# Will this change to a Trainium2 kernel pass its check?

The kernel runs 3 model parts in a row (nemotron, olmoe, olmo) on the 8 cores of one Trainium2 chip. It is written with Tile and Bass and kept as a source tree under src/, which a build step joins into one file. The check builds it, runs it in the instruction-level simulator with the race detector on, and compares the outputs with a reference. The source before the change passes.

## The change

~~~diff
--- a/src/common/rope.py
+++ b/src/common/rope.py
@@ -1,16 +1,16 @@
 from src.common.types import ALU
-def load_rows(nc, dst, cos, sin):
-    half = cos.shape[1]
+def load_rows(queue, dst, cos, sin):
     for i, src in enumerate((cos, sin)):
-        for j in range(2):
-            nc.scalar.dma_start(out=dst[:, i, j * half : (j + 1) * half], in_=src)
+        queue.dma_start(out=dst[:, i, :], in_=src)
 def tables(nc, arena, consts, cos_sin, cs, half):
     bank = arena.bank(name="tables")
     at = 0
     for rows in cs:
         t = rows.shape[0]
         for i in range(2):
-            nc.tensor.matmul(bank[0 : 2 * half, i * 256 + at : i * 256 + at + t], lhsT=rows[:, i, :], rhs=consts.ident[0:t, 0:t], start=True, stop=True)
+            for j in range(2):
+                out = bank[j * half : (j + 1) * half, i * 256 + at : i * 256 + at + t]
+                nc.tensor.matmul(out, lhsT=rows[:, i, :], rhs=consts.ident[0:t, 0:t], start=True, stop=True)
         at += t
     if 2 * half < 128:
         nc.vector.memset(cos_sin[:, 0, :], 1.0)
--- a/src/common/vectors.py
+++ b/src/common/vectors.py
@@ -1,10 +1,10 @@
 from src.common.transpose import to_columns
 from src.common.types import BF
-def load(kit, rows, vectors):
+def load(queue, rows, vectors):
     at = 0
     for v in vectors:
         n = v.shape[0] // 128
-        kit.nc.scalar.dma_start(out=rows[at : at + n, :], in_=v.rearrange("(j p) -> j p", p=128))
+        queue.dma_start(out=rows[at : at + n, :], in_=v.rearrange("(j p) -> j p", p=128))
         at += n
     return at
 def columns(kit, rows, count, gain, gain_b=None):
--- a/src/nemotron/plan.py
+++ b/src/nemotron/plan.py
@@ -14,8 +14,8 @@
         "n_rows": ((128,), BF, s, s),
         "n_gain": ((54,), F32, s, s + 3),
         "n_gain_b": ((54,), BF, s, s + 3),
-        "n_cs0": ((2, 64), BF, s, s),
-        "n_cs1": ((2, 64), BF, s, s),
+        "n_cs0": ((2, 32), BF, s, s),
+        "n_cs1": ((2, 32), BF, s, s),
         "n_cos_sin": ((2, T), BF, s, s + 2),
         "n_bn0": ((6, 6), F32, s, s),
         "n_bn1": ((6, 6), F32, s, s),
--- a/src/nemotron/start.py
+++ b/src/nemotron/start.py
@@ -5,7 +5,7 @@
 from src.nemotron.config import BLOCKS, HALF, T, TILES
 def gains(kit, st):
     rows = kit.arena.place("n_rows")
-    n = vectors.load(kit, rows, [kit.ins["nemotron_" + name] for name in ("g_a", "b_a", "g_m", "b_m")])
+    n = vectors.load(kit.nc.scalar, rows, [kit.ins["nemotron_" + name] for name in ("g_a", "b_a", "g_m", "b_m")])
     st.gain, st.gain_b = kit.arena.place("n_gain"), kit.arena.place("n_gain_b")
     vectors.columns(kit, rows, n, st.gain, st.gain_b)
 def load(kit, st):
@@ -14,10 +14,11 @@
     st.own = [kit.arena.place(f"n_own{i}") for i in range(2)]
     for i, (t0, n) in enumerate(TILES):
         nc.sync.dma_start(out=st.x[i][0:n, :], in_=x[t0 : t0 + n, :])
-        nc.scalar.dma_start(out=st.own[i][0:n, :], in_=x[t0 : t0 + n, bass.ds(kit.pid * 384, 384)])
+    for i, (t0, n) in enumerate(TILES):
+        nc.sync.dma_start(out=st.own[i][0:n, :], in_=x[t0 : t0 + n, bass.ds(kit.pid * 384, 384)])
     cs = [kit.arena.place(f"n_cs{i}") for i in range(2)]
     for i, (t0, n) in enumerate(TILES):
-        rope.load_rows(nc, cs[i][0:n], kit.ins["nemotron_cos"][t0 : t0 + n, :], kit.ins["nemotron_sin"][t0 : t0 + n, :])
+        rope.load_rows(nc.scalar, cs[i][0:n], kit.ins["nemotron_cos"][t0 : t0 + n, :], kit.ins["nemotron_sin"][t0 : t0 + n, :])
     st.cs = [cs[i][0:n] for i, (_, n) in enumerate(TILES)]
 def turn(kit, st):
     nc = kit.nc
--- a/src/olmo/start.py
+++ b/src/olmo/start.py
@@ -1,16 +1,18 @@
 from src.common import vectors
 from src.common.types import ALU, BF
 from src.olmo.config import CHUNK, HALF, PAIRS
-def set_up(kit, st):
+def load(kit, st):
     nc, a, ins = kit.nc, kit.arena, kit.ins
-    rows = a.place("o_rows")
-    n = vectors.load(kit, rows, [ins["olmo_" + name] for name in ("g_qn", "g_kn", "g_a2", "g_m2")])
+    st.rows = a.place("o_rows")
+    n = vectors.load(nc.sync, st.rows, [ins["olmo_" + name] for name in ("g_qn", "g_kn", "g_a2", "g_m2")])
     for i, name in enumerate(("cos", "sin")):
         for j in range(2):
-            nc.scalar.dma_start(out=rows[n + i : n + i + 1, j * HALF : (j + 1) * HALF], in_=ins["olmo_" + name][:, :])
-    st.gain = a.place("o_gain")
-    vectors.columns(kit, rows, n + 2, st.gain)
-    nc.vector.tensor_scalar(st.gain[0:HALF, 9:10], st.gain[0:HALF, 9:10], -1.0, None, op0=ALU.mult)
+            nc.sync.dma_start(out=st.rows[n + i : n + i + 1, j * HALF : (j + 1) * HALF], in_=ins["olmo_" + name][:, :])
+    st.count = n + 2
+def set_up(kit, st):
+    st.gain = kit.arena.place("o_gain")
+    vectors.columns(kit, st.rows, st.count, st.gain)
+    kit.nc.vector.tensor_scalar(st.gain[0:HALF, 9:10], st.gain[0:HALF, 9:10], -1.0, None, op0=ALU.mult)
 def keys(kit, st):
     nc, a = kit.nc, kit.arena
     for i in range(PAIRS // CHUNK):
--- a/src/olmoe/plan.py
+++ b/src/olmoe/plan.py
@@ -10,7 +10,7 @@
     return {
         "e_rows": ((128,), BF, s - 6, s - 6),
         "e_gain": ((22,), F32, s - 6, s + 3),
-        "e_cs": ((2, 128), BF, s - 6, s - 6),
+        "e_cs": ((2, 64), BF, s - 6, s - 6),
         "e_cos_sin": ((2, T), BF, s - 6, s + 2),
         "e_gates": ((EXPERTS,), BF, s - 6, s - 6),
         "e_diag": ((EXPERTS, T), BF, s - 6, s - 6),
--- a/src/olmoe/start.py
+++ b/src/olmoe/start.py
@@ -3,19 +3,19 @@
 from src.common.norms import rstd
 from src.common.types import ALU
 from src.olmoe.config import BLOCKS, D, EXPERTS, HALF, OWN, T
+def load(kit, st):
+    nc, a, ins = kit.nc, kit.arena, kit.ins
+    st.rows, st.cs, st.gates = a.place("e_rows"), a.place("e_cs"), a.place("e_gates")
+    st.count = vectors.load(nc.sync, st.rows, [ins["olmoe_" + name] for name in ("g_a", "g_qn", "g_kn", "g_m")])
+    rope.load_rows(nc.sync, st.cs[:], ins["olmoe_cos"][:, :], ins["olmoe_sin"][:, :])
+    nc.sync.dma_start(out=st.gates[:], in_=ins["olmoe_gates"][:, :])
 def set_up(kit, st):
-    nc, a, ins = kit.nc, kit.arena, kit.ins
-    rows = a.place("e_rows")
-    n = vectors.load(kit, rows, [ins["olmoe_" + name] for name in ("g_a", "g_qn", "g_kn", "g_m")])
-    st.gain = a.place("e_gain")
-    vectors.columns(kit, rows, n, st.gain)
-    cs, st.cos_sin = a.place("e_cs"), a.place("e_cos_sin")
-    rope.load_rows(nc, cs[:], ins["olmoe_cos"][:, :], ins["olmoe_sin"][:, :])
-    rope.tables(nc, a, kit.consts, st.cos_sin, [cs[:]], HALF)
-    gates, diag, st.gate_rows = a.place("e_gates"), a.place("e_diag"), a.place("e_gate_rows")
-    nc.scalar.dma_start(out=gates[:], in_=ins["olmoe_gates"][:, :])
+    nc, a = kit.nc, kit.arena
+    st.gain, st.cos_sin, st.gate_rows, diag = a.place("e_gain"), a.place("e_cos_sin"), a.place("e_gate_rows"), a.place("e_diag")
+    vectors.columns(kit, st.rows, st.count, st.gain)
+    rope.tables(nc, a, kit.consts, st.cos_sin, [st.cs[:]], HALF)
     for e in range(EXPERTS):
-        nc.gpsimd.tensor_scalar(diag[:, e, :], kit.consts.ident[:], gates[:, e : e + 1], None, op0=ALU.mult)
+        nc.gpsimd.tensor_scalar(diag[:, e, :], kit.consts.ident[:], st.gates[:, e : e + 1], None, op0=ALU.mult)
     bank = a.bank(name="gates")
     nc.tensor.matmul(bank[:], lhsT=kit.consts.ones[:], rhs=diag[:].rearrange("p e t -> p (e t)"), start=True, stop=True)
     nc.vector.tensor_copy(st.gate_rows[:].rearrange("p e t -> p (e t)"), bank[:])
--- a/src/schedule.py
+++ b/src/schedule.py
@@ -51,9 +51,11 @@
             stream.pump()
         n_start.run(kit, n)
         n_qkv.run(kit, n)
+        e_start.load(kit, e)
+        o_start.load(kit, o)
+        n_attend.run(kit, n)
         e_start.set_up(kit, e)
         o_start.set_up(kit, o)
-        n_attend.run(kit, n)
         n_out.run(kit, n)
         n_up.run(kit, n)
         n_down.run(kit, n)
~~~

## Review

The change narrows the cos and sin rows, splits a matmul, and moves loads to other queues and earlier places. How does src/schedule.py order the sections and number the steps that the plans refer to?

~~~text
$ cat -n src/schedule.py | sed -n '1,79p'
1	from types import SimpleNamespace
2	from concourse.mybir import EngineType
3	from src.common import consts
4	from src.common.arena import Arena
5	from src.common.kit import Kit
6	from src.common.section import Sections
7	from src.common.stream import SLOT, Stream
8	from src.common.types import BF
9	from src.nemotron import attend as n_attend
10	from src.nemotron import down as n_down
11	from src.nemotron import hand_over as n_hand_over
12	from src.nemotron import out as n_out
13	from src.nemotron import plan as n_plan
14	from src.nemotron import qkv as n_qkv
15	from src.nemotron import start as n_start
16	from src.nemotron import up as n_up
17	from src.olmo import finish as o_finish
18	from src.olmo import mix as o_mix
19	from src.olmo import mlp as o_mlp
20	from src.olmo import out as o_out
21	from src.olmo import plan as o_plan
22	from src.olmo import qkv as o_qkv
23	from src.olmo import scores as o_scores
24	from src.olmo import start as o_start
25	from src.olmoe import attend as e_attend
26	from src.olmoe import experts as e_experts
27	from src.olmoe import hand_over as e_hand_over
28	from src.olmoe import out as e_out
29	from src.olmoe import plan as e_plan
30	from src.olmoe import qkv as e_qkv
31	from src.olmoe import start as e_start
32	SLOTS = 19
33	FIRST = {"nemotron": 0, "olmoe": 7, "olmo": 13}
34	def program(tc, ins, outs):
35	    nc = tc.nc
36	    plan = consts.tiles(0, 99) | n_plan.tiles(FIRST["nemotron"]) | e_plan.tiles(FIRST["olmoe"]) | o_plan.tiles(FIRST["olmo"])
37	    plan |= {"x_1": ((8, 576), BF, 6, 9), "x_2": ((8, 256), BF, 12, 17)}
38	    with (
39	        tc.tile_pool(name="arena", bufs=1) as pool,
40	        tc.psum_pool(name="psum", bufs=8) as psum,
41	        tc.manual_schedule(engines={EngineType.PE, EngineType.SP}),
42	    ):
43	        arena = Arena(tc, pool, psum, plan, SLOTS * SLOT * 2)
44	        stream = Stream(tc, pool, SLOTS)
45	        kit = Kit(tc, nc, ins, outs, arena, consts.Consts(nc, arena), stream, Sections(tc, stream), nc.partition_id())
46	        loads = n_plan.loads(ins) + e_plan.loads(ins)
47	        stream.plan(loads + o_plan.loads(ins), [name for name, _ in loads] + o_plan.freed())
48	        n, e, o = SimpleNamespace(), SimpleNamespace(), SimpleNamespace()
49	        n_start.load(kit, n)
50	        with kit.sections("fill"):
51	            stream.pump()
52	        n_start.run(kit, n)
53	        n_qkv.run(kit, n)
54	        e_start.set_up(kit, e)
55	        o_start.set_up(kit, o)
56	        n_attend.run(kit, n)
57	        n_out.run(kit, n)
58	        n_up.run(kit, n)
59	        n_down.run(kit, n)
60	        x_1 = arena.place("x_1")
61	        n_hand_over.run(kit, n, x_1[:])
62	        e_start.run(kit, e, x_1[:].rearrange("p r (m t) -> p (r m) t", m=3))
63	        n_hand_over.store(kit, x_1[:])
64	        e_qkv.run(kit, e)
65	        e_attend.run(kit, e)
66	        e_out.run(kit, e)
67	        e_experts.run(kit, e)
68	        o_start.keys(kit, o)
69	        x_2 = arena.place("x_2")
70	        e_hand_over.run(kit, e, x_2[:])
71	        e_hand_over.store(kit, x_2[:])
72	        x = x_2[:].rearrange("p r (m t) -> p (r m) t", m=2)[:, :, 0:48]
73	        o.x = x_2
74	        o_qkv.run(kit, o, x)
75	        o_scores.run(kit, o)
76	        o_mix.run(kit, o)
77	        o_out.run(kit, o)
78	        o_mlp.run(kit, o, x)
79	        o_finish.run(kit, o)
~~~

src/schedule.py imports Arena from src/common/arena.py. How does the arena place named tiles and rotate banks, and does placement depend on call order?

~~~text
$ cat -n src/common/arena.py | sed -n '1,32p'
1	from src.common.types import BF, F32, size_of
2	BANK = 2048
3	BANKS = 8
4	class Arena:
5	    def __init__(self, tc, pool, psum, tiles, fixed):
6	        self.tc, self.pool, self.psum, self.tiles = tc, pool, psum, tiles
7	        self.at, self.top = lay_out(tiles, fixed)
8	    def place(self, name, parts=128):
9	        free, dtype, _, _ = self.tiles[name]
10	        return self.pool.tile([parts, *free], dtype, name=name, tag=name, bufs=1, offset=self.at[name])
11	    def bank(self, dtype=F32, name="bank"):
12	        return self.psum.tile([128, BANK // size_of(dtype)], dtype, name=name, tag="bank")
13	def bytes_of(free, dtype):
14	    n = size_of(dtype)
15	    for f in free:
16	        n *= f
17	    return -(-n // 64) * 64
18	def lay_out(tiles, fixed):
19	    at, top, placed = {}, fixed, []
20	    order = sorted(tiles, key=lambda n: (-(tiles[n][3] - tiles[n][2]), -bytes_of(*tiles[n][:2])))
21	    for name in order:
22	        free, dtype, born, dies = tiles[name]
23	        size, spot = bytes_of(free, dtype), fixed
24	        rivals = sorted((at[o], at[o] + bytes_of(*tiles[o][:2])) for o in placed if tiles[o][2] <= dies and born <= tiles[o][3])
25	        for low, high in rivals:
26	            if spot + size <= low:
27	                break
28	            spot = max(spot, high)
29	        at[name] = spot
30	        placed.append(name)
31	        top = max(top, spot + size)
32	    return at, top
~~~

The arena lays tiles out by the lifetimes in the plans. Which lifetimes does src/nemotron/plan.py give the nemotron tiles?

~~~text
$ cat -n src/nemotron/plan.py | sed -n '1,70p'
1	from src.common.types import ALL, BF, F32
2	from src.common.weights import rows
3	from src.nemotron.config import BLOCKS, FF, HEADS, OWN, T, WIDE
4	def shards():
5	    cols = (None, ALL)
6	    spec = {"w_q": cols, "w_k": cols, "w_v": cols, "w_o": cols, "w_up": cols, "w_down": (ALL, None), "g_m": (ALL,), "b_m": (ALL,)}
7	    return {"nemotron_" + k: v for k, v in spec.items()}
8	def tiles(s):
9	    return {
10	        "n_x0": ((3072,), BF, s, s + 1),
11	        "n_x1": ((3072,), BF, s, s + 1),
12	        "n_own0": ((384,), BF, s, s + 3),
13	        "n_own1": ((384,), BF, s, s + 3),
14	        "n_rows": ((128,), BF, s, s),
15	        "n_gain": ((54,), F32, s, s + 3),
16	        "n_gain_b": ((54,), BF, s, s + 3),
17	        "n_cs0": ((2, 64), BF, s, s),
18	        "n_cs1": ((2, 64), BF, s, s),
19	        "n_cos_sin": ((2, T), BF, s, s + 2),
20	        "n_bn0": ((6, 6), F32, s, s),
21	        "n_bn1": ((6, 6), F32, s, s),
22	        "n_mv": ((2, 2), F32, s, s),
23	        "n_diag": ((2, 2, 128), F32, s, s),
24	        "n_stat_a": ((2, T), F32, s, s + 1),
25	        "n_xg": ((BLOCKS, WIDE), BF, s, s + 1),
26	        "n_cols_a": ((5, 2), F32, s + 1, s + 1),
27	        "n_cols_m": ((FF, 2), F32, s + 4, s + 4),
28	        "n_t1": ((5, T), F32, s + 1, s + 2),
29	        "n_qkv": ((5, T), BF, s + 1, s + 2),
30	        "n_v": ((2, 128), BF, s + 2, s + 2),
31	        "n_rot": ((4, T), BF, s + 2, s + 2),
32	        "n_tmp": ((4, T), BF, s + 2, s + 2),
33	        "n_s0": ((HEADS, 128), F32, s + 2, s + 2),
34	        "n_s1": ((HEADS, T), F32, s + 2, s + 2),
35	        "n_small0": ((9,), F32, s + 2, s + 2),
36	        "n_small1": ((9,), F32, s + 2, s + 2),
37	        "n_p0": ((HEADS, 128), BF, s + 2, s + 2),
38	        "n_p1": ((HEADS, T), BF, s + 2, s + 2),
39	        "n_pt0": ((HEADS, T), BF, s + 2, s + 2),
40	        "n_pt1": ((HEADS, 64), BF, s + 2, s + 2),
41	        "n_mix": ((HEADS, T), BF, s + 2, s + 3),
42	        "n_mixes": ((8, HEADS, T), BF, s + 2, s + 3),
43	        "n_x_mid": ((OWN, T), F32, s + 3, s + 6),
44	        "n_sq": ((OWN, T), F32, s + 3, s + 4),
45	        "n_send": ((OWN, WIDE), BF, s + 3, s + 4),
46	        "n_sums": ((2, T), F32, s + 3, s + 4),
47	        "n_all": ((8, OWN, WIDE), BF, s + 3, s + 4),
48	        "n_all_sums": ((2, T), F32, s + 3, s + 4),
49	        "n_stat_m": ((3, T), F32, s + 4, s + 4),
50	        "n_u1": ((FF, T), F32, s + 4, s + 5),
51	        "n_hid": ((FF, T), BF, s + 4, s + 5),
52	        "n_part": ((BLOCKS, T), BF, s + 5, s + 6),
53	        "n_parts": ((8, OWN, T), BF, s + 5, s + 6),
54	        "n_y": ((OWN, T), BF, s + 6, s + 7),
55	        "n_out": ((3072,), BF, s + 6, s + 8),
56	        "n_out1": ((3072,), BF, s + 6, s + 8),
57	    }
58	def loads(ins):
59	    w = {k: ins["nemotron_w_" + k] for k in ("q", "k", "v", "o", "up", "down")}
60	    out = []
61	    for i in range(4):
62	        out.append((f"n_qkv{i}", [rows(w[x], 6 * i, 6) for x in "qkv"]))
63	    for i in range(3):
64	        out.append((f"n_o{i}", [rows(w["o"], 8 * i, 8)]))
65	    for third in range(3):
66	        for i in range(3):
67	            out.append((f"n_up{third}{i}", [rows(w["up"], 8 * i, 8, third * 384, third * 384 + 384)]))
68	    for core in range(8):
69	        out.append((f"n_down{core}", [rows(w["down"], 0, 9, core * 384, core * 384 + 384)]))
70	    return out
~~~

Which lifetimes does src/olmoe/plan.py give e_rows, e_cs, e_gates and their neighbours?

~~~text
$ cat -n src/olmoe/plan.py | sed -n '1,63p'
1	from src.common.types import ALL, BF, F32
2	from src.common.weights import rows
3	from src.olmoe.config import BLOCKS, EXPERTS, FF, OWN, T
4	def shards():
5	    cols, first = (None, ALL), (ALL, None, None)
6	    spec = {"w_q": cols, "w_k": cols, "w_v": cols, "w_o": cols, "g_qn": (ALL,), "g_kn": (ALL,), "g_m": (ALL,), "gates": cols}
7	    spec |= {"w_gate": first, "w_up": first, "w_down": first}
8	    return {"olmoe_" + k: v for k, v in spec.items()}
9	def tiles(s):
10	    return {
11	        "e_rows": ((128,), BF, s - 6, s - 6),
12	        "e_gain": ((22,), F32, s - 6, s + 3),
13	        "e_cs": ((2, 128), BF, s - 6, s - 6),
14	        "e_cos_sin": ((2, T), BF, s - 6, s + 2),
15	        "e_gates": ((EXPERTS,), BF, s - 6, s - 6),
16	        "e_diag": ((EXPERTS, T), BF, s - 6, s - 6),
17	        "e_gate_rows": ((EXPERTS, T), F32, s - 6, s + 4),
18	        "e_xg": ((BLOCKS, T), BF, s, s + 1),
19	        "e_xsq": ((BLOCKS, T), BF, s, s),
20	        "e_r": ((T,), F32, s, s + 1),
21	        "e_own": ((OWN, T), BF, s, s + 3),
22	        "e_qkv": ((6, T), BF, s + 1, s + 2),
23	        "e_qsq": ((4, T), BF, s + 1, s + 2),
24	        "e_qsum": ((2, T), F32, s + 1, s + 2),
25	        "e_qsums": ((2, T), F32, s + 1, s + 2),
26	        "e_rqk": ((2, T), F32, s + 2, s + 2),
27	        "e_qg": ((4, T), BF, s + 2, s + 2),
28	        "e_tmp": ((4, T), BF, s + 2, s + 2),
29	        "e_rot": ((4, T), BF, s + 2, s + 2),
30	        "e_v": ((2, T), BF, s + 2, s + 2),
31	        "e_s": ((2, T), F32, s + 2, s + 2),
32	        "e_small": ((6,), F32, s + 2, s + 2),
33	        "e_p": ((2, T), BF, s + 2, s + 2),
34	        "e_pt": ((2, T), BF, s + 2, s + 2),
35	        "e_mix": ((2, T), BF, s + 2, s + 3),
36	        "e_mixes": ((8, 2 * T), BF, s + 2, s + 3),
37	        "e_x_mid": ((OWN, T), F32, s + 3, s + 5),
38	        "e_send": ((OWN, T), BF, s + 3, s + 4),
39	        "e_msq": ((OWN, T), BF, s + 3, s + 4),
40	        "e_msum": ((T,), F32, s + 3, s + 4),
41	        "e_all": ((8, OWN * T), BF, s + 3, s + 4),
42	        "e_msums": ((T,), F32, s + 3, s + 4),
43	        "e_rm": ((T,), F32, s + 4, s + 4),
44	        "e_rg": ((EXPERTS, T), F32, s + 4, s + 4),
45	        "e_act0": ((FF, T), F32, s + 4, s + 4),
46	        "e_act1": ((FF, T), F32, s + 4, s + 4),
47	        "e_upg0": ((FF, T), F32, s + 4, s + 4),
48	        "e_upg1": ((FF, T), F32, s + 4, s + 4),
49	        "e_hid0": ((FF, T), BF, s + 4, s + 4),
50	        "e_hid1": ((FF, T), BF, s + 4, s + 4),
51	        "e_part": ((BLOCKS, T), BF, s + 4, s + 5),
52	        "e_parts": ((8, OWN * T), BF, s + 4, s + 5),
53	        "e_y": ((OWN, T), BF, s + 5, s + 6),
54	        "e_out": ((2048,), BF, s + 5, s + 7),
55	    }
56	def loads(ins):
57	    w = {k: ins["olmoe_w_" + k] for k in ("q", "k", "v", "o", "gate", "up", "down")}
58	    out = [("e_" + x, [rows(w[x], 0, 16)]) for x in "qkvo"]
59	    for e in range(EXPERTS):
60	        for x in ("gate", "up"):
61	            out += [(f"e_{x}{e}{i}", [rows(w[x][e], 8 * i, 8)]) for i in range(2)]
62	        out += [(f"e_down{e}{i}", [rows(w["down"][e], 0, 4, c * 512, c * 512 + 512) for c in (2 * i, 2 * i + 1)]) for i in range(2)]
63	    return out
~~~

The files show that src/olmoe/plan.py, with s = 7 from src/schedule.py line 33, gives e_rows, e_cs, e_gates and e_diag lifetime 1 to 1, yet n_attend, with tiles of lifetime 2, now runs before their readers. Candidate hazards: shared bytes across n_attend, PE or queue order, narrower rows, partition offsets in matmuls. Which tiles does n_attend place?

~~~text
$ cat -n src/nemotron/attend.py | sed -n '1,61p'
1	from src.common import rope
2	from src.common.exchange import gather
3	from src.common.softmax import masked, softmax
4	from src.common.types import ALU, BF
5	from src.nemotron.config import HEADS, SCALE, T
6	def turn(kit, st):
7	    nc, a = kit.nc, kit.arena
8	    st.rot, tmp = a.place("n_rot"), a.place("n_tmp")
9	    for i in range(2):
10	        bank = a.bank(name="swap")
11	        nc.tensor.matmul(bank[:, 0 : 2 * T], lhsT=kit.consts.swap_32[:], rhs=st.qkv[:, 2 * i : 2 * i + 2, :], start=True, stop=True)
12	        pair = slice(2 * i, 2 * i + 2)
13	        swapped = bank[:, 0 : 2 * T].rearrange("p (a b) -> p a b", a=2)
14	        rope.rotate(nc, st.rot[:, pair, :], st.qkv[:, pair, :], swapped, st.cos_sin[:, 0, :], st.cos_sin[:, 1, :], tmp[:, pair, :])
15	    v = a.bank(BF, "v")
16	    st.v = a.place("n_v")
17	    nc.tensor.transpose(out=v[:, 0:128], in_=st.qkv[:, 4, 0:128], identity=kit.consts.ident[:])
18	    nc.tensor.transpose(out=v[0:64, 128:256], in_=st.qkv[:, 4, 128:192], identity=kit.consts.ident[:])
19	    nc.scalar.copy(st.v[:, 0, :], v[:, 0:128])
20	    nc.scalar.copy(st.v[0:64, 1, :], v[0:64, 128:256])
21	def scores(kit, st):
22	    nc, a = kit.nc, kit.arena
23	    k = st.rot[:, 3, :]
24	    b0, b1, b2 = (a.bank(name=f"score{i}") for i in range(3))
25	    for h in range(HEADS):
26	        nc.tensor.matmul(b0[:, h * 128 : h * 128 + 128], lhsT=st.rot[:, h, 0:128], rhs=k[:, 0:128], start=True, stop=True)
27	    for h in range(HEADS):
28	        out = b1[0:64, h * T : (h + 1) * T] if h < 2 else b2[0:64, 0:T]
29	        nc.tensor.matmul(out, lhsT=st.rot[:, h, 128:T], rhs=k, start=True, stop=True)
30	    s0, s1 = a.place("n_s0"), a.place("n_s1")
31	    masked(nc, s0[:], b0[:, 0 : 3 * 128].rearrange("p (h r) -> p h r", h=3), kit.consts.causal[:], SCALE)
32	    masked(nc, s1[0:64, 0:2, :], b1[0:64, 0 : 2 * T].rearrange("p (h r) -> p h r", h=2), kit.consts.causal_tail[0:64, :], SCALE)
33	    masked(nc, s1[0:64, 2:3, :], b2[0:64, 0:T].unsqueeze(1), kit.consts.causal_tail[0:64, :], SCALE)
34	    st.p0, st.p1 = a.place("n_p0"), a.place("n_p1")
35	    softmax(nc, st.p0[:], s0[:], a.place("n_small0")[:])
36	    softmax(nc, st.p1[0:64], s1[0:64], a.place("n_small1")[0:64])
37	def values(kit, st):
38	    nc, a, ident = kit.nc, kit.arena, kit.consts.ident
39	    t0, t1 = a.bank(BF, "pt0"), a.bank(BF, "pt1")
40	    for h in range(HEADS):
41	        nc.tensor.transpose(out=t0[:, h * T : h * T + 128], in_=st.p0[:, h, :], identity=ident[:])
42	        nc.tensor.transpose(out=t0[:, h * T + 128 : h * T + T], in_=st.p1[0:64, h, 0:128], identity=ident[0:64, 0:64])
43	        nc.tensor.transpose(out=t1[0:64, h * 64 : h * 64 + 64], in_=st.p1[0:64, h, 128:T], identity=ident[0:64, 0:64])
44	    pt0, pt1 = a.place("n_pt0"), a.place("n_pt1")
45	    nc.vector.tensor_copy(pt0[:].rearrange("p h t -> p (h t)"), t0[:, 0 : HEADS * T])
46	    nc.scalar.copy(pt1[0:64].rearrange("p h t -> p (h t)"), t1[0:64, 0 : HEADS * 64])
47	    mix = a.place("n_mix")
48	    for h in range(HEADS):
49	        out = a.bank(name="mix")
50	        nc.tensor.matmul(out[:, 0:T], lhsT=st.v[:, 0, :], rhs=pt0[:, h, :], start=True, stop=False, skip_group_check=True)
51	        nc.tensor.matmul(out[:, 128:T], lhsT=st.v[0:64, 1, :], rhs=pt1[0:64, h, :], start=False, stop=True, skip_group_check=True)
52	        if h % 2:
53	            nc.vector.tensor_copy(mix[:, h, :], out[:, 0:T])
54	        else:
55	            nc.scalar.copy(mix[:, h, :], out[:, 0:T])
56	    st.mixes = a.place("n_mixes")
57	    gather(kit.tc, st.mixes[:].rearrange("p r h t -> p r (h t)"), mix[:].rearrange("p h t -> p (h t)"))
58	def run(kit, st):
59	    turn(kit, st)
60	    scores(kit, st)
61	    values(kit, st)
~~~

Which constants share the arena, and with what sizes, so that offsets can be computed?

~~~text
$ cat -n src/common/consts.py | sed -n '1,36p'
1	from concourse.masks import make_causal_mask, make_identity
2	from src.common.types import BF, F32, MASKED
3	def tiles(first, last):
4	    return {
5	        "ident_f": ((128,), F32, first, last),
6	        "ident": ((128,), BF, first, last),
7	        "ones_f": ((128,), F32, first, last),
8	        "ones": ((128,), BF, first, last),
9	        "causal": ((128,), F32, first, last),
10	        "causal_tail": ((192,), F32, first, last),
11	        "eps": ((2,), F32, first, last),
12	        "swap_64": ((128,), BF, first, last),
13	        "swap_32": ((128,), BF, first, last),
14	    }
15	class Consts:
16	    def __init__(self, nc, arena):
17	        self.ident_f, self.ident = arena.place("ident_f"), arena.place("ident")
18	        self.ones_f, self.ones = arena.place("ones_f"), arena.place("ones")
19	        self.causal, self.causal_tail = arena.place("causal"), arena.place("causal_tail")
20	        self.swap_64, self.swap_32 = arena.place("swap_64"), arena.place("swap_32")
21	        eps = arena.place("eps")
22	        nc.vector.memset(eps[:, 0:1], 1e-05)
23	        nc.vector.memset(eps[:, 1:2], 1e-06)
24	        self.eps_5, self.eps_6 = eps[:, 0:1], eps[:, 1:2]
25	        make_identity(nc, self.ident_f[:])
26	        nc.vector.tensor_copy(self.ident[:], self.ident_f[:])
27	        nc.vector.memset(self.ones_f[:], 1.0)
28	        nc.vector.memset(self.ones[:], 1.0)
29	        make_causal_mask(nc, self.causal[:], mask_val=MASKED)
30	        nc.gpsimd.memset(self.causal_tail[:, 0:128], 0.0)
31	        nc.gpsimd.tensor_copy(self.causal_tail[0:64, 128:192], self.causal[0:64, 0:64])
32	        for swap, n in ((self.swap_64, 64), (self.swap_32, 32)):
33	            nc.vector.tensor_copy(swap[:, 0:n], self.ident[:, n : 2 * n])
34	            nc.vector.tensor_copy(swap[:, n : 2 * n], self.ident[:, 0:n])
35	            if 2 * n < 128:
36	                nc.vector.tensor_copy(swap[:, 2 * n :], self.ident[:, 2 * n :])
~~~

The arena offsets depend on the sizes of constants in the configuration files. Which values do T, WIDE, HEADS, BLOCKS, FF, OWN, EXPERTS, HALF and SLOT hold?

~~~text
$ grep -rnE '^[A-Z_, ]+ = ' src
src/nemotron/config.py:1:NAME = "nemotron"
src/nemotron/config.py:2:T = 192
src/nemotron/config.py:3:TILES = ((0, 128), (128, 64))
src/nemotron/config.py:4:D = 3072
src/nemotron/config.py:5:BLOCKS = 24
src/nemotron/config.py:6:OWN = 3
src/nemotron/config.py:7:HEADS = 3
src/nemotron/config.py:8:HALF = 32
src/nemotron/config.py:9:FF = 9
src/nemotron/config.py:10:SCALE = 0.088388348
src/nemotron/config.py:11:WIDE = T + 2
src/nemotron/config.py:12:UP_PER = 2
src/schedule.py:32:SLOTS = 19
src/schedule.py:33:FIRST = {"nemotron": 0, "olmoe": 7, "olmo": 13}
src/common/section.py:1:ENGINES = ("pe", "act", "dve", "pool", "sp")
src/common/arena.py:2:BANK = 2048
src/common/arena.py:3:BANKS = 8
src/common/stream.py:3:SLOT = 4096
src/common/types.py:2:BF = mybir.dt.bfloat16
src/common/types.py:4:ALU = mybir.AluOpType
src/common/types.py:5:ACT = mybir.ActivationFunctionType
src/common/types.py:6:X = mybir.AxisListType.X
src/common/types.py:7:CORES = 8
src/common/types.py:8:GROUPS = [list(range(CORES))]
src/common/types.py:9:P = 128
src/common/types.py:10:ALL = ("core_a", "core_b", "hbm")
src/common/types.py:11:MASKED = -1.0e30
src/build.py:13:SRC = Path(__file__).resolve().parent
src/build.py:14:NAME = (SRC / "NAME").read_text().strip()
src/build.py:15:FUNCS = (ast.FunctionDef, ast.AsyncFunctionDef, ast.Lambda)
src/build.py:16:COMPS = (ast.ListComp, ast.SetComp, ast.DictComp, ast.GeneratorExp)
src/build.py:155:LOADED = {}
src/olmoe/config.py:1:T = 128
src/olmoe/config.py:2:D = 2048
src/olmoe/config.py:3:BLOCKS = 16
src/olmoe/config.py:4:OWN = 2
src/olmoe/config.py:5:HEADS = 2
src/olmoe/config.py:6:EXPERTS = 4
src/olmoe/config.py:7:FF = 4
src/olmoe/config.py:8:HALF = 64
(52 lines in all)
~~~

The arena passes an explicit offset to pool.tile. Which pages in docs say how an offset, a release of a tile and a deadlock are handled?

~~~text
$ grep -rnE 'offset=|[Rr]eleas|[Dd]eadlock' docs
(library or docs, not printed)
~~~

Tile page docs/trainium-docs/programming-models/02-tile.md lines 48 and 206 pointed to offset waits and to cycles on a manually ordered engine. Which users does a first write wait for?

~~~text
$ cat -n docs/trainium-docs/programming-models/02-tile.md | sed -n '46,67p'
(library or docs, not printed)
~~~

src/nemotron/attend.py stores n_mixes in st.mixes. Where does n_out read it?

~~~text
$ cat -n src/nemotron/out.py | sed -n '1,37p'
1	from src.common.exchange import gather_both
2	from src.common.linear import groups
3	from src.common.types import ACT, ALU
4	from src.nemotron.config import OWN, T, TILES
5	def run(kit, st):
6	    nc, a, c = kit.nc, kit.arena, kit.consts
7	    banks = [a.bank(name="out") for _ in range(2)]
8	    with kit.sections("n_out") as sec:
9	        for i in range(3):
10	            (w,) = kit.stream.take(f"n_o{i}")
11	            last = groups(nc, banks, T, 2, range(8 * i, 8 * i + 8), OWN, lambda kb, m, w=w, i=i: w[:, kb - 8 * i, m * 128 : m * 128 + 128],
12	                          lambda kb: st.mixes[:, kb // 3, kb % 3, :], first=i == 0, last=False)
13	            token = kit.stream.end(f"n_o{i}", last)
14	        sec.finished(token, *banks, st.mixes)
15	    for m in range(OWN):
16	        for i, (t0, n) in enumerate(TILES):
17	            at = (m % 2) * T + t0
18	            nc.tensor.matmul(banks[m // 2][:, at : at + n], lhsT=st.own[i][0:n, m * 128 : m * 128 + 128], rhs=c.ident[0:n, 0:n],
19	                             start=False, stop=True, skip_group_check=True)
20	    st.x_mid, send = a.place("n_x_mid"), a.place("n_send")
21	    nc.vector.tensor_copy(send[:, :, T], st.gain_b[:, 48:51])
22	    nc.vector.tensor_copy(send[:, :, T + 1], st.gain_b[:, 51:54])
23	    for m in range(OWN):
24	        acc = banks[m // 2][:, (m % 2) * T : (m % 2 + 1) * T]
25	        nc.scalar.activation(send[:, m, 0:T], acc, ACT.Copy, scale=st.gain[:, 48 + m : 49 + m])
26	        nc.vector.tensor_copy(st.x_mid[:, m, :], acc)
27	    st.all = a.place("n_all")
28	    sq = a.place("n_sq")
29	    nc.vector.tensor_tensor(sq[:], st.x_mid[:], st.x_mid[:], op=ALU.mult)
30	    sums_bank = a.bank(name="sums")
31	    for m in range(OWN):
32	        for i, v in enumerate((st.x_mid, sq)):
33	            nc.tensor.matmul(sums_bank[0:1, i * T : (i + 1) * T], lhsT=c.ones_f[:, 0:1], rhs=v[:, m, :], start=m == 0 and i == 0, stop=m == OWN - 1, skip_group_check=True)
34	    sums = a.place("n_sums")
35	    nc.scalar.copy(sums[0:1].rearrange("p a t -> p (a t)"), sums_bank[0:1, 0 : 2 * T])
36	    st.all_sums = a.place("n_all_sums")
37	    gather_both(kit.tc, st.all[:].rearrange("p r m t -> p r (m t)"), send[:].rearrange("p m t -> p (m t)"), st.all_sums[0:8].rearrange("p a t -> p (a t)"), sums[0:1].rearrange("p a t -> p (a t)"))
~~~

The split matmul writes partitions 32 to 63 for nemotron and 64 to 127 for olmoe, from 32 or 64 columns. Which text of the tensor engine page says where an output of 32 or 64 columns may start?

~~~text
$ grep -rnE 'tile_position|output partition|out.*partitions? (32|64)|array tiling|column tile' docs/trainium-docs/engines/01-tensor-engine.md
(library or docs, not printed)
~~~

n_out multiplies through groups, imported from src/common/linear.py. Which engine issues the matmul that reads n_mixes?

~~~text
$ cat -n src/common/linear.py | sed -n '1,16p'
1	def groups(nc, banks, width, per, ks, count, lhsT, rhs, first=True, last=True):
2	    for i, k in enumerate(ks):
3	        for m in range(count):
4	            b, g = divmod(m, per)
5	            ins = nc.tensor.matmul(
6	                banks[b][:, g * width : (g + 1) * width],
7	                lhsT=lhsT(k, m),
8	                rhs=rhs(k),
9	                start=first and i == 0 and g == 0,
10	                stop=last and i == len(ks) - 1,
11	                skip_group_check=True,
12	            )
13	    return ins
14	def fold(nc, out, ident, every, parts=8):
15	    for r in range(parts):
16	        nc.tensor.matmul(out, lhsT=ident, rhs=every(r), start=r == 0, stop=r == parts - 1, skip_group_check=True)
~~~

src/common/linear.py line 5 shows the groups matmul on PE, so n_out reads n_mixes on PE. In the arena layout n_mixes holds bytes 27008 to 36224 above the ring, and e_diag 32000 to 33024. Does the build meet the cycle that these orders imply?

## Verdict

1. The change moves n_attend before e_start.set_up and o_start.set_up, while the plan keeps e_rows, e_cs, e_gates and e_diag at lifetime 1 to 1; n_mixes is 2 to 3, so lay_out may share bytes.
2. Offsets above the ring: n_xg 8832-18176, n_x0 to 24320, n_x1 to 30464, n_stat_a to 32000, n_t1 36224-40064. n_mixes (9216 bytes) follows n_all at 27008 and ends at 36224. The phase 1 tiles take the gap from 32000: e_diag 32000-33024, then e_rows and e_cs, and e_gates 33856-33920. All lie inside n_mixes.
3. Before, set_up finished with these tiles before the gather (attend.py line 57) wrote n_mixes.
4. Now e_diag is written after n_mixes, so it waits for the last use of n_mixes, the PE matmuls of n_out (out.py line 11, linear.py line 5). PE is in manual order, and the gates matmul that reads e_diag stands before n_out. That is a cycle.
5. A second cycle: the n_mixes write waits for the readers of e_gates, which write e_diag, which waits for n_mixes.
6. Output starts 32 and 64 are legal column tiles by the engine page, and the split writes the same rows. The order of the new SP loads against ring loads was not worked through and stays open. PSUM bank rotation is also open. The cycle weighs most.

Forecast: deadlock.

## The check

~~~text
tile_stack_nemotron_olmoe_olmo.py: 43 modules, 1348 lines
E   concourse.bass_interp.DeadlockException: Deadlock detected!
E   Tile n_mixes_623 (needed by I-625, InstRemoteDMABroadcastHostgenTriggerAnt from src/common/exchange.py:3) is waiting for a slot of tag 'n_mixes' (without tag= or offset=, a tile's tag is its name) of pool 'arena' (bufs=1); live tiles on the bytes of that tag's free slots: e_gates_526, o_rows_534.
E   If tiles on the same bytes must be live at the same time, give one of them other bytes, for example with offset= or a larger ring window.
Core 0 deadlocked waiting for tile slot n_mixes_623 (space=SB, bytes=1179648, tag=Some("n_mixes_arena_95")) in I-625
(cores stuck: [0]; every core's waits and its program are in check.log)
1 failed
~~~

## Finding the cause

The build met the cycle: n_mixes_623 waits for the bytes of e_gates_526 and o_rows_534. The lifetimes in src/olmoe/plan.py and src/olmo/plan.py still say 1 to 1. Does the build go through once they cover step 2, where set_up now reads them?

The message names the broadcast in src/common/exchange.py line 3, writing n_mixes_623, blocked by the live tiles e_gates_526 and o_rows_534. The change in src/schedule.py loads both tiles before n_attend.run and reads them in set_up after it, but the plans end them at step 1 (s - 6 and s - 12), so lay_out puts them on bytes of n_mixes, which begins at step 2. The gather waits for their readers. The e_gates reader writes e_diag, also at step 1 and on bytes of n_mixes, so it has to wait until n_out has read n_mixes. On PE, in written order, the gates matmul reads e_diag before n_out, and the o_rows transpose stands behind that matmul. The try plans the loaded tiles for steps 1 to 2 and e_diag for step 2.

~~~diff
--- a/src/olmo/plan.py
+++ b/src/olmo/plan.py
@@ -8,7 +8,7 @@
     return {"olmo_" + k: v for k, v in spec.items()}
 def tiles(s):
     return {
-        "o_rows": ((128,), BF, s - 12, s - 12),
+        "o_rows": ((128,), BF, s - 12, s - 11),
         "o_gain": ((10,), F32, s - 12, s + 5),
         "o_qkv": ((6, B), BF, s, s + 2),
         "o_qsq": ((4, B), BF, s, s + 1),
--- a/src/olmoe/plan.py
+++ b/src/olmoe/plan.py
@@ -8,12 +8,12 @@
     return {"olmoe_" + k: v for k, v in spec.items()}
 def tiles(s):
     return {
-        "e_rows": ((128,), BF, s - 6, s - 6),
+        "e_rows": ((128,), BF, s - 6, s - 5),
         "e_gain": ((22,), F32, s - 6, s + 3),
-        "e_cs": ((2, 64), BF, s - 6, s - 6),
+        "e_cs": ((2, 64), BF, s - 6, s - 5),
         "e_cos_sin": ((2, T), BF, s - 6, s + 2),
-        "e_gates": ((EXPERTS,), BF, s - 6, s - 6),
-        "e_diag": ((EXPERTS, T), BF, s - 6, s - 6),
+        "e_gates": ((EXPERTS,), BF, s - 6, s - 5),
+        "e_diag": ((EXPERTS, T), BF, s - 5, s - 5),
         "e_gate_rows": ((EXPERTS, T), F32, s - 6, s + 4),
         "e_xg": ((BLOCKS, T), BF, s, s + 1),
         "e_xsq": ((BLOCKS, T), BF, s, s),
~~~

The build likely orders every instruction and the check passes. The loaded rows land above n_qkv, from byte 41984 over the ring, and e_diag lands outside n_mixes, so the gather waits for none of them. The order of the new SP loads and the partition split stay the less certain parts.

~~~text
tile_stack_nemotron_olmoe_olmo.py: 43 modules, 1348 lines
Relative error of output 0 in the simulator: 4.843e-03
Relative error of output 1 in the simulator: 5.624e-03
Relative error of output 2 in the simulator: 7.382e-03
1 passed
~~~

The fix was run again with one part left out at a time (lines of the changed kernel):
- src/olmo/plan.py:11: not needed, the check passes without it.
- src/olmoe/plan.py:11: not needed, the check passes without it.
- src/olmoe/plan.py:13: not needed, the check passes without it.
- src/olmoe/plan.py:15: needed, the last part left.

What is left of the fix, which passes:

~~~diff
--- a/src/olmoe/plan.py
+++ b/src/olmoe/plan.py
@@ -12,8 +12,8 @@
         "e_gain": ((22,), F32, s - 6, s + 3),
         "e_cs": ((2, 64), BF, s - 6, s - 6),
         "e_cos_sin": ((2, T), BF, s - 6, s + 2),
-        "e_gates": ((EXPERTS,), BF, s - 6, s - 6),
-        "e_diag": ((EXPERTS, T), BF, s - 6, s - 6),
+        "e_gates": ((EXPERTS,), BF, s - 6, s - 5),
+        "e_diag": ((EXPERTS, T), BF, s - 5, s - 5),
         "e_gate_rows": ((EXPERTS, T), F32, s - 6, s + 4),
         "e_xg": ((BLOCKS, T), BF, s, s + 1),
         "e_xsq": ((BLOCKS, T), BF, s, s),
~~~

## Why

The change to src/schedule.py runs n_attend before e_start.set_up, while src/olmoe/plan.py still ended e_gates and e_diag at step 1, on bytes of n_mixes. The gather's write of n_mixes waited for the reader of e_gates, which writes e_diag; e_diag in turn waited for n_out's reads of n_mixes, written after the gates matmul on the ordered PE. The build stopped, naming e_gates and o_rows. It passed with e_gates at steps 1 to 2 and e_diag at 2, and e_rows, e_cs and o_rows left at step 1; as one part moved both tiles, the runs do not isolate either.

In these runs the build failed when e_gates and e_diag shared n_mixes' bytes and their reads were written after its gather, and held when those reads were written before it or the planned lifetimes of both covered step 2.

Read before the verdict: src/schedule.py:1-79, src/common/arena.py:1-32, src/nemotron/plan.py:1-70, src/olmoe/plan.py:1-63, src/nemotron/attend.py:1-61, src/common/consts.py:1-36, docs/trainium-docs/programming-models/02-tile.md:46-67, src/nemotron/out.py:1-37, src/common/linear.py:1-16.
